# Will this change to a Trainium2 kernel pass its check?

The kernel runs 3 model parts in a row (siglip, confl, internlm) on the 8 cores of one Trainium2 chip. It is written with Tile and Bass and kept as a source tree under src/, which a build step joins into one file. The check builds it, runs it in the instruction-level simulator with the race detector on, and compares the outputs with a reference. The source before the change passes.

## The change

~~~diff
--- a/src/confl/last.py
+++ b/src/confl/last.py
@@ -77,10 +77,12 @@
         self.n = e.cf.send[i].shape[2] // 64
         self.bank = [(0 if i % 2 else 5) + j for j in range(self.n)]
         self.todo = [(j, k) for j in range(self.n) for k in range(4)]
-    def deal(self, count=None):
+    def deal(self, count=None, hidden=()):
         e, s = self.e, self.e.cf
         for j, k in self.todo[:count]:
             m = 3 * self.i + j
+            if hidden and j == 0:
+                e.nc.tensor.wait_ge(*hidden[k])
             op = e.nc.tensor.matmul(e.A.f32(self.bank[j], N), lhsT=s.f2down[:, k, m * 128 : (m + 1) * 128], rhs=s.hid[k][:, 0:N], start=k == 0, stop=k == 3)
             if k == 3:
                 self.full.append(self.pe(op))
@@ -106,21 +108,18 @@
     rs = s.rall[:].rearrange("p r t -> p (r t)")[:, 0:N]
     done = {}
     with e.tc.tile_critical(done=done):
+        ac(table(e, AF.Sqrt))
+        done[ac.at()] = aps(e.c.scrap)
         for m in range(4):
             ps = A.f32(m, N)
             nc.vector.wait_ge(pe.sem, pe(up(e, m, 1, A.f32(m, OTHERS, 64), slice(0, OTHERS))))
-            nc.scalar.wait_ge(dv.sem, dv(nc.vector.tensor_tensor(ps, ps, rs, OP.mult)))
-            ac(nc.scalar.activation(s.hid[m][:, 0:N], ps, AF.Silu, bias=bias(e, m)))
-            done[ac.at()] = aps(s.hid[m]) + banks(e, m)
-        done[ac.at()] += aps(s.cols2)
+            dv(nc.vector.tensor_tensor(ps, ps, rs, OP.mult))
         done[dv.at()] = aps(s.rall) + banks(e, 0, 1, 2, 3)
         done[pe.at()] = aps(s.f2up, s.hall1) + banks(e, 0, 1, 2, 3)
-        ac(table(e, AF.Sqrt))
-        done[ac.at()] = aps(e.c.scrap)
 def norm_ahead(e):
     nc, s, A, c = e.nc, e.cf, e.A, e.c
     pe, dv, ac = counts(e, "pe", "dv", "ac")
-    total, mean, var = A.f32(4, K, N16), A.f32(3, N16), A.f32(4, 144)[:, 128:144]
+    total, mean, var = A.f32(4, K, N16), A.f32(7, N16), A.f32(4, 144)[:, 128:144]
     rs = c.rs[:, 0:N16]
     done = {}
     with e.tc.tile_critical(done=done):
@@ -147,18 +146,22 @@
             op = nc.tensor.matmul(var, lhsT=c.ones_b[:], rhs=s.sqz[:, k, :], start=k == 0, stop=k == K - 1)
         nc.scalar.wait_ge(pe.sem, pe(op))
         nc.vector.wait_ge(ac.sem, ac(nc.scalar.activation(rs, var, AF.Sqrt, bias=c.eps[:, 1:2], scale=1.0 / D)))
+        ac(table(e, AF.Silu))
+        hidden = []
+        for m in range(4):
+            hidden.append((ac.sem, ac(nc.scalar.activation(s.hid[m][:, 0:N], A.f32(m, N), AF.Silu, bias=bias(e, m)))))
         for piece in pieces:
-            piece.deal()
+            piece.deal(hidden=hidden)
         nc.vector.wait_ge(dv.sem, dv(nc.vector.reciprocal(rs, rs)))
         nc.vector.wait_ge(dv.sem, scaled)
         nc.vector.wait_ge(dv.sem, dv(nc.vector.tensor_tensor(s.cgz[:], s.cgz[:], over(rs, K, N16), OP.mult)))
         dv(nc.vector.tensor_tensor(s.yz[:], s.cgz[:], spread(vec(s, "b_out"), N16), OP.add))
         done[dv.at()] = aps(s.yz)
-        done[ac.at()] = aps(s.cenz, s.sqz, c.rs, c.eps) + banks(e, 4)
+        done[ac.at()] = aps(s.cenz, s.sqz, c.rs, c.eps, c.scrap, s.cols2, *s.hid) + banks(e, 0, 1, 2, 3, 4)
         pieces[0].empty(dv, ac, (1,))
         pieces[1].empty(dv, ac, (0, 2))
         done[pe.at()] = aps(s.f2down, *s.hid, s.xmz, s.sqz, c.ident_b, c.ones_b) + banks(e, *range(8))
-        done[dv.at()] = pieces[0].used() + pieces[1].used() + aps(s.xz, s.cenz, s.cgz, c.rs, s.cols) + banks(e, 3, 4)
+        done[dv.at()] = pieces[0].used() + pieces[1].used() + aps(s.xz, s.cenz, s.cgz, c.rs, s.cols) + banks(e, 4)
         done[ac.at()] = pieces[0].used() + pieces[1].used()
     e.X.gather(s.zall[:], s.yz[:].rearrange("p m t -> p (m t)"), hold=True)
     for piece in pieces:
--- a/src/schedule.py
+++ b/src/schedule.py
@@ -27,7 +27,7 @@
     cf_load.vectors(e)
     il_load.vectors(e)
     cf_load.diagonals(e, range(0, 2))
-    e.stream.sent(e.sg.h0, e.sg.h1)
+    e.stream.sent(e.sg.h0)
     cf_load.weights_qkv(e)
     cf_load.weights_ffn1(e, "down")
     cache.load_keys(e, range(4, 8))
@@ -40,7 +40,7 @@
     cf_ffn.norm_first(e)
     cf_load.diagonals(e, range(2, 5))
     cache.turn_keys(e, range(0, 4), by_act=True, fill=2)
-    e.stream.sent(e.cf.h0, e.cf.h1, e.c.rs)
+    e.stream.sent(e.cf.h0)
     cf_load.weights_out(e)
     il_load.angles(e)
     cache.load_keys(e, range(8, 9))
@@ -54,7 +54,7 @@
     sg_ffn.send(e)
     cache.turn_keys(e, range(7, 9), by_act=True, fill=4)
     cf_load.diagonals(e, range(5, 8))
-    e.stream.sent(e.cf.h0, e.cf.h1)
+    e.stream.sent(e.cf.h0)
     cf_load.weights_pw1(e, 0)
     cf_load.weights_pw1(e, 1)
     cache.load_keys(e, range(9, 12))
@@ -77,28 +77,29 @@
     conv.finish(e)
     cf_ffn.norm_second(e)
     cf_ffn.residuals(e)
-    e.stream.came(e.cf.rall)
+    e.stream.sent(e.cf.h0)
+    cache.load_values(e, range(2, 3))
     sg_ffn.store(e)
     cache.turn_keys(e, (13, 12, 15, 14))
-    il_qkv.merge(e, range(5))
+    il_qkv.merge(e, range(6))
     keep_warm(e, 5, 1)
     last.ahead(e)
     last.ahead_down(e)
-    il_qkv.merge(e, range(5, 8))
+    il_qkv.merge(e, range(6, 8))
     e.stream.sent(e.cf.sendz)
     cache.load_values(e, range(0, 1))
     last.others(e)
     last.norm_ahead(e)
     e.stream.sent(e.cf.yz)
     cache.load_values(e, range(1, 2))
+    e.stream.sent(e.cf.send1)
+    cache.load_values(e, range(3, 4))
+    il_load.weights_out(e, 0)
+    il_load.weights_out(e, 1)
     il_attn.clear(e)
     keep_warm(e, 7, 0, e.il.w[7:])
 def internlm(e):
     il_qkv.qkv(e, last.Piece)
-    e.stream.sent(e.cf.send2)
-    cache.load_values(e, range(2, 4))
-    il_load.weights_out(e, 0)
-    il_load.weights_out(e, 1)
     il_attn.scores(e, lambda: last.sums(e))
     il_attn.mix(e, last.Norm)
     keep_warm(e, 2, 5)
~~~

## Review

The diff moves the four Silu activations from last.others into last.norm_ahead and moves the mean from bank 3 to bank 7. Which engine reads and writes banks 0 to 7 around these hunks, and in what order, in src/confl/last.py?

~~~text
$ cat -n src/confl/last.py | sed -n '60,139p'
60	        done[pe.at()] = aps(s.f2down, *s.hidz) + banks(e, 5, 6)
61	        out = s.sendz[:].rearrange("p c (m a j) -> p m a c j", m=8, a=2)
62	        for i in range(2):
63	            src = A.f32(5 + i, 4, 2, 8, 8)
64	            engine, count, copy = ((nc.vector, dv, nc.vector.tensor_copy), (nc.scalar, ac, nc.scalar.copy))[i]
65	            engine.wait_ge(pe.sem, pe.n - 1 + i)
66	            for a in range(2):
67	                op = copy(out[:, 4 * i : 4 * i + 4, a], src[:, :, a])
68	            count(op)
69	            done[count.at()] = aps(s.sendz)
70	            count.behind(engine)
71	            done[count.at()] = banks(e, 5 + i)
72	    e.X.scatter(s.recvz[:], s.sendz[:])
73	    nc.gpsimd.tensor_copy(s.xbz[:].rearrange("p m (a j) -> p a m j", a=2), s.recvx[:, OTHERS:8, :].rearrange("p a (m j) -> p a m j", m=K))
74	class Piece:
75	    def __init__(self, e, i, pe):
76	        self.e, self.i, self.pe, self.full = e, i, pe, []
77	        self.n = e.cf.send[i].shape[2] // 64
78	        self.bank = [(0 if i % 2 else 5) + j for j in range(self.n)]
79	        self.todo = [(j, k) for j in range(self.n) for k in range(4)]
80	    def deal(self, count=None):
81	        e, s = self.e, self.e.cf
82	        for j, k in self.todo[:count]:
83	            m = 3 * self.i + j
84	            op = e.nc.tensor.matmul(e.A.f32(self.bank[j], N), lhsT=s.f2down[:, k, m * 128 : (m + 1) * 128], rhs=s.hid[k][:, 0:N], start=k == 0, stop=k == 3)
85	            if k == 3:
86	                self.full.append(self.pe(op))
87	        self.todo = self.todo[count:] if count else []
88	    def empty(self, dv, ac, by_dve):
89	        nc, e, piece = self.e.nc, self.e, self.e.cf.send[self.i]
90	        for j, bank in enumerate(self.bank):
91	            dst, src = piece[:, 0:OTHERS, j * 64 : (j + 1) * 64], e.A.f32(bank, OTHERS, 64)
92	            if j in by_dve:
93	                nc.vector.wait_ge(self.pe.sem, self.full[j])
94	                dv(nc.vector.tensor_copy(dst, src))
95	            else:
96	                nc.scalar.wait_ge(self.pe.sem, self.full[j])
97	                ac(nc.scalar.copy(dst, src))
98	    def used(self):
99	        return aps(self.e.cf.send[self.i]) + banks(self.e, *self.bank)
100	    def scatter(self):
101	        self.e.X.claim(f"recv{self.i}")
102	        self.e.X.scatter(self.e.cf.recv[self.i][:], self.e.cf.send[self.i][:])
103	def others(e):
104	    nc, s, A = e.nc, e.cf, e.A
105	    pe, dv, ac = counts(e, "pe", "dv", "ac")
106	    rs = s.rall[:].rearrange("p r t -> p (r t)")[:, 0:N]
107	    done = {}
108	    with e.tc.tile_critical(done=done):
109	        for m in range(4):
110	            ps = A.f32(m, N)
111	            nc.vector.wait_ge(pe.sem, pe(up(e, m, 1, A.f32(m, OTHERS, 64), slice(0, OTHERS))))
112	            nc.scalar.wait_ge(dv.sem, dv(nc.vector.tensor_tensor(ps, ps, rs, OP.mult)))
113	            ac(nc.scalar.activation(s.hid[m][:, 0:N], ps, AF.Silu, bias=bias(e, m)))
114	            done[ac.at()] = aps(s.hid[m]) + banks(e, m)
115	        done[ac.at()] += aps(s.cols2)
116	        done[dv.at()] = aps(s.rall) + banks(e, 0, 1, 2, 3)
117	        done[pe.at()] = aps(s.f2up, s.hall1) + banks(e, 0, 1, 2, 3)
118	        ac(table(e, AF.Sqrt))
119	        done[ac.at()] = aps(e.c.scrap)
120	def norm_ahead(e):
121	    nc, s, A, c = e.nc, e.cf, e.A, e.c
122	    pe, dv, ac = counts(e, "pe", "dv", "ac")
123	    total, mean, var = A.f32(4, K, N16), A.f32(3, N16), A.f32(4, 144)[:, 128:144]
124	    rs = c.rs[:, 0:N16]
125	    done = {}
126	    with e.tc.tile_critical(done=done):
127	        pieces = [Piece(e, i, pe) for i in range(2)]
128	        for r in range(8):
129	            op = nc.tensor.matmul(A.f32(4, 128), lhsT=c.ident_b[:], rhs=s.recvz[:, r, :], start=r == 0, stop=r == 7)
130	        nc.vector.wait_ge(pe.sem, pe(op))
131	        xm = dv(nc.vector.scalar_tensor_tensor(s.xmz[:], total, 0.5, s.xbz[:], op0=OP.mult, op1=OP.add))
132	        dv(nc.vector.scalar_tensor_tensor(s.xz[:], total, 0.5, s.xbz[:], op0=OP.mult, op1=OP.add))
133	        done[pe.at()] = aps(s.recvz)
134	        done[dv.at()] = aps(s.xbz, s.xmz)
135	        nc.tensor.wait_ge(dv.sem, xm)
136	        for k in range(K):
137	            op = nc.tensor.matmul(mean, lhsT=c.ones_b[:], rhs=s.xmz[:, k, :], start=k == 0, stop=k == K - 1)
138	        nc.vector.wait_ge(pe.sem, pe(op))
139	        nc.vector.wait_ge(dv.sem, dv.n)
~~~

Piece 0 starts at bank 5 and Piece 1 at bank 0, and mean is written by PE at line 137 before any deal. From the diff hunk at line 147: when is mean last read, and what follows on PE, DVE and ACT?

~~~text
$ cat -n src/confl/last.py | sed -n '137,212p'
137	            op = nc.tensor.matmul(mean, lhsT=c.ones_b[:], rhs=s.xmz[:, k, :], start=k == 0, stop=k == K - 1)
138	        nc.vector.wait_ge(pe.sem, pe(op))
139	        nc.vector.wait_ge(dv.sem, dv.n)
140	        cen = dv(nc.vector.scalar_tensor_tensor(s.cenz[:], over(mean, K, N16), -1.0 / D, s.xz[:], op0=OP.mult, op1=OP.add))
141	        nc.scalar.wait_ge(dv.sem, cen)
142	        squared = ac(nc.scalar.activation(s.sqz[:], s.cenz[:], AF.Square))
143	        nc.vector.wait_ge(dv.sem, cen)
144	        scaled = dv(nc.vector.tensor_tensor(s.cgz[:], s.cenz[:], spread(vec(s, "g_out"), N16), OP.mult))
145	        nc.tensor.wait_ge(ac.sem, squared)
146	        for k in range(K):
147	            op = nc.tensor.matmul(var, lhsT=c.ones_b[:], rhs=s.sqz[:, k, :], start=k == 0, stop=k == K - 1)
148	        nc.scalar.wait_ge(pe.sem, pe(op))
149	        nc.vector.wait_ge(ac.sem, ac(nc.scalar.activation(rs, var, AF.Sqrt, bias=c.eps[:, 1:2], scale=1.0 / D)))
150	        for piece in pieces:
151	            piece.deal()
152	        nc.vector.wait_ge(dv.sem, dv(nc.vector.reciprocal(rs, rs)))
153	        nc.vector.wait_ge(dv.sem, scaled)
154	        nc.vector.wait_ge(dv.sem, dv(nc.vector.tensor_tensor(s.cgz[:], s.cgz[:], over(rs, K, N16), OP.mult)))
155	        dv(nc.vector.tensor_tensor(s.yz[:], s.cgz[:], spread(vec(s, "b_out"), N16), OP.add))
156	        done[dv.at()] = aps(s.yz)
157	        done[ac.at()] = aps(s.cenz, s.sqz, c.rs, c.eps) + banks(e, 4)
158	        pieces[0].empty(dv, ac, (1,))
159	        pieces[1].empty(dv, ac, (0, 2))
160	        done[pe.at()] = aps(s.f2down, *s.hid, s.xmz, s.sqz, c.ident_b, c.ones_b) + banks(e, *range(8))
161	        done[dv.at()] = pieces[0].used() + pieces[1].used() + aps(s.xz, s.cenz, s.cgz, c.rs, s.cols) + banks(e, 3, 4)
162	        done[ac.at()] = pieces[0].used() + pieces[1].used()
163	    e.X.gather(s.zall[:], s.yz[:].rearrange("p m t -> p (m t)"), hold=True)
164	    for piece in pieces:
165	        piece.scatter()
166	def sums(e):
167	    return f.sums(e, e.cf.recv[0:2], SUMS[0:2])
168	class Norm:
169	    def __init__(self, e, pe, dv, ac):
170	        self.e, self.pe, self.dv, self.ac = e, pe, dv, ac
171	        s = e.cf
172	        self.cen, self.cb, self.sq, self.rs = s.cen[:, :, 0:W], s.cb, s.sq[:, :, 0:W], e.c.rs[:, 0:W]
173	        self.mean, self.var = e.A.f32(7, W), e.A.f32(4, W)
174	        self.halves = ((0, 4), (4, 8))
175	    def total(self):
176	        s = self.e.cf
177	        op, _ = f.sums(self.e, s.recv[2:], SUMS[2:])
178	        self.e.nc.vector.wait_ge(self.pe.sem, self.pe(op))
179	        self.added = f.added(self.e, self.dv, s.recv, SUMS, 0.5, s.xb, [s.xm, s.xf])
180	    def center(self):
181	        nc, s, pe, dv, ac = self.e.nc, self.e.cf, self.pe, self.dv, self.ac
182	        nc.tensor.wait_ge(dv.sem, self.added[0])
183	        nc.vector.wait_ge(dv.sem, self.added[1])
184	        for k in range(K):
185	            op = nc.tensor.matmul(self.mean, lhsT=self.e.c.ones_b[:], rhs=s.xm[:, k, :], start=k == 0, stop=k == K - 1)
186	        nc.vector.wait_ge(pe.sem, pe(op))
187	        self.squares = []
188	        for a, b in self.halves:
189	            at = dv(nc.vector.scalar_tensor_tensor(self.cen[:, a:b, :], over(self.mean, 4, W), -1.0 / D, s.xf[:, a:b, :], op0=OP.mult, op1=OP.add))
190	            nc.scalar.wait_ge(dv.sem, at)
191	            self.squares.append(ac(nc.scalar.activation(self.sq[:, a:b, :], self.cen[:, a:b, :], AF.Square)))
192	    def variance(self):
193	        nc, pe, dv, ac = self.e.nc, self.pe, self.dv, self.ac
194	        for (a, b), at in zip(self.halves, self.squares):
195	            nc.tensor.wait_ge(ac.sem, at)
196	            for k in range(a, b):
197	                op = nc.tensor.matmul(self.var, lhsT=self.e.c.ones_b[:], rhs=self.sq[:, k, :], start=k == 0, stop=k == K - 1)
198	        nc.scalar.wait_ge(pe.sem, pe(op))
199	        nc.vector.wait_ge(ac.sem, ac(nc.scalar.activation(self.rs, self.var, AF.Sqrt, bias=self.e.c.eps[:, 1:2], scale=1.0 / D)))
200	        nc.vector.wait_ge(dv.sem, dv(nc.vector.reciprocal(self.rs, self.rs)))
201	        self.scaled = [dv(nc.vector.tensor_tensor(self.cb[:, a:b, :], self.cen[:, a:b, :], over(self.rs, 4, W), OP.mult)) for a, b in self.halves]
202	    def out(self, half):
203	        nc, s, dv, ac = self.e.nc, self.e.cf, self.dv, self.ac
204	        g, b = vec(s, "g_out"), vec(s, "b_out")
205	        for engine in (nc.vector, nc.scalar):
206	            engine.wait_ge(dv.sem, self.scaled[half])
207	        for k in range(4 * half, 4 * half + 4):
208	            o, x, gain, add = s.yT[:, k, :], self.cb[:, k, :], g[:, k : k + 1], b[:, k : k + 1]
209	            if k % 4 < 2:
210	                dv(nc.vector.tensor_scalar(o, x, gain, add, op0=OP.mult, op1=OP.add))
211	            else:
212	                ac(nc.scalar.activation(o, x, AF.Identity, bias=add, scale=gain))
~~~

Mean is last read at line 140 and PE passes line 145 only after squared, which ACT starts after cen, so Piece 0's bank 7 write is ordered. Hazards named: memory under values 2 and 3 loaded earlier, dropped h1 and rs waits, merge(6) order, hid and banks 0-3 across criticals. From the diff's stream.sent and load_values: where are these set?

~~~text
$ grep -rnE 'def (sent|came|load_values|weights_out|merge|table|counts|weights_ffn1|load_keys|store|clear|keep_warm|qkv)\b|stream\.(sent|came)|tile_critical\(self|Stream\(|class Stream|vt\b|values' src
src/main.py:23:        self.stream = Stream(tc)
src/schedule.py:20:    e.stream.sent(e.sg.mixs)
src/schedule.py:30:    e.stream.sent(e.sg.h0, e.sg.h1)
src/schedule.py:43:    e.stream.sent(e.cf.h0, e.cf.h1, e.c.rs)
src/schedule.py:57:    e.stream.sent(e.cf.h0, e.cf.h1)
src/schedule.py:69:    e.stream.sent(e.cf.mixs)
src/schedule.py:80:    e.stream.came(e.cf.rall)
src/schedule.py:88:    e.stream.sent(e.cf.sendz)
src/schedule.py:89:    cache.load_values(e, range(0, 1))
src/schedule.py:92:    e.stream.sent(e.cf.yz)
src/schedule.py:93:    cache.load_values(e, range(1, 2))
src/schedule.py:98:    e.stream.sent(e.cf.send2)
src/schedule.py:99:    cache.load_values(e, range(2, 4))
src/internlm/attn.py:49:def clear(e):
src/internlm/cache.py:3:def load_keys(e, chunks):
src/internlm/cache.py:32:def load_values(e, chunks):
src/internlm/load.py:13:def weights_out(e, half):
src/internlm/qkv.py:4:def merge(e, ks):
src/internlm/qkv.py:7:    slots = {k % 2: s.tmp[k % 2] for k in ks}.values()
src/internlm/qkv.py:17:def qkv(e, Piece):
src/internlm/out.py:28:def store(e):
src/common/proj.py:66:def store(e, out, every, queue="sync"):
src/common/stream.py:2:class Stream:
src/common/stream.py:21:    def sent(self, *tiles):
src/common/stream.py:24:    def came(self, *tiles):
src/common/order.py:25:def counts(e, *names):
src/common/order.py:27:def table(e, func):
src/common/order.py:34:def keep_warm(e, bank, n, ahead=()):
src/common/exchange.py:11:    def sent(self, every, mine):
src/common/exchange.py:34:                    self.cc.wait_inc(sem, sum(t.peer_dma_mask.bit_count() for t in to.values()), acquire=[every])
src/confl/attn.py:16:            def values():
src/confl/attn.py:19:            return values
src/confl/conv.py:71:        def product(g, values):
src/confl/conv.py:82:        values = scaled(0, 1)
src/confl/conv.py:84:        product(0, values)
src/confl/load.py:47:def weights_ffn1(e, part):
src/confl/load.py:52:def weights_out(e):
src/confl/qkv.py:23:def qkv(e):
src/confl/out.py:6:def store(e):
src/build.py:68:        self.imports = list(dict.fromkeys([m for m, _, _ in self.names.values()] + list(self.modules.values())))
(44 lines in all)
~~~

The list puts sent and came at src/common/stream.py:21 and 24, load_values at src/internlm/cache.py:32 and merge at src/internlm/qkv.py:4. What do sent and came add to the next loads, and would dropping h1 or rs, as the diff does, leave a load's memory unguarded?

~~~text
$ cat -n src/common/stream.py | sed -n '1,50p'
1	RINGS = {"sync": 16, "scalar": 2, "gpsimd": 4}
2	class Stream:
3	    def __init__(self, tc):
4	        self.tc, self.turn = tc, dict.fromkeys(RINGS, 0)
5	        self.ring = {q: [tc.alloc_semaphore(f"load_{q}{i}") for i in range(n)] for q, n in RINGS.items()}
6	    def load(self, tile, parts, queue="sync"):
7	        sem = self.ring[queue][self.turn[queue] % RINGS[queue]]
8	        self.turn[queue] += 1
9	        with self.tc.tile_critical(done={(sem, 16 * len(parts)): [tile[:]]}):
10	            for out, src in parts:
11	                getattr(self.tc.nc, queue).dma_start(out=out, in_=src).then_inc(sem, 16)
12	    def whole(self, *items, queue="sync"):
13	        for tile, src in items:
14	            self.load(tile, [(tile[:], src)], queue)
15	    def rows(self, rows, parts):
16	        at, items = 0, []
17	        for vec, n, w in parts:
18	            items.append((rows[at : at + n, 0:w], vec.rearrange("(a b) -> a b", b=w)))
19	            at += n
20	        self.load(rows, items)
21	    def sent(self, *tiles):
22	        sync = self.tc.nc.sync
23	        sync.clobber_nop([sync.lower_ap(t[:]) for t in tiles])
24	    def came(self, *tiles):
25	        sync = self.tc.nc.sync
26	        sync.keepalive_nop([sync.lower_ap(t[:]) for t in tiles])
27	def blocks(ap):
28	    return ap.rearrange("(k p) f -> p k f", p=128)
~~~

The list puts the loads behind the diff in src/internlm/cache.py and src/internlm/load.py and the tiles of each part are likely laid out elsewhere. From the diff's load_values, weights_out, h1, send1 and rall: which lines place the tiles in memory?

~~~text
$ grep -rnE '\b(sg|cf|il|s)\.?.*(place|tile)\(|def (place|plan|at|over|under|reuse)\b|"(v|vals|values|rall|send[0-9z]*|recv[0-9z]*|h[01]|hid[0-9z]*|hall1|yz|f2down|f2up|w_out|wo)"' src
src/internlm/load.py:12:    e.stream.load(s.wqkv, [(s.wqkv[:, :, a : a + w], blocks(i["internlm_w_" + n])) for n, a, w in (("q", 0, 256), ("k", 256, 128), ("v", 384, 128))])
src/common/norm.py:4:def over(row, K, W):
src/common/arena.py:23:    def place(self, name, shape, dtype, offset):
src/common/arena.py:29:        return Placed({k: self.place(prefix + k, s, d, o) for k, (o, s, d) in plan.items()})
src/common/order.py:20:    def at(self, n=None):
src/common/attn.py:78:        (mo, 4 * len(groups)): aps(*tensors["send"]),
src/confl/attn.py:31:        "qk": [s.q0, s.q1, s.k], "small": s.small, "send": [s.mixs],
src/confl/plan.py:19:    "wo": (W_C + 6144, [128, K, 1024], BF),
src/confl/plan.py:24:    "f2up": (W_C, [128, K, 512], BF),
src/confl/plan.py:25:    "f2down": (W_C + 8192, [128, 4, 1024], BF),
src/confl/plan.py:31:    "h0": (ACT + 7840, [128, 4, W], BF),
src/confl/plan.py:32:    "h1": (ACT + 8352, [128, 4, W], BF),
src/confl/plan.py:34:    "hall1": (ACT + 13312, [128, 8, 4 * W], BF),
src/confl/plan.py:36:    "rall": (ACT + 18432, [128, 8, W], F32),
src/confl/plan.py:49:    "v": (ACT + 40960, [128, 4, 2, 65], BF),
src/confl/plan.py:67:    "recvz": (W_B + 2048, [128, 8, 128], BF),
src/confl/plan.py:69:    "sendz": (MID + 4096, [128, 8, 128], BF),
src/confl/plan.py:75:    "yz": (MID + 30464, [128, K, 16], BF),
src/confl/plan.py:82:ARRIVALS = ("mixr", "hall0", "hall1", "rall", "recv0", "recv1", "recv2", "recvx", "recvz", "halo", "zall", "yall")
src/build.py:47:        self.prefix = "" if name == "src.main" else name.removeprefix("src.").replace(".", "_") + "__"
src/build.py:181:    def place(name):
src/siglip/attn.py:46:        "qk": [s.q0, s.q1, s.k0, s.k1], "small": s.top, "send": [s.mixs],
src/siglip/plan.py:10:    "wo": (W_A + 7776, [128, K, 1152], BF),
src/siglip/plan.py:19:    "v": (ACT + 31744, [128, 4, 2, 73], BF),
src/siglip/plan.py:32:    "rall": (ACT + 5760, [128, 8, W], F32),
src/siglip/plan.py:35:    "hall1": (ACT + 13312, [128, 8, 5 * W], BF),
src/siglip/plan.py:36:    "h0": (ACT + 18432, [128, 4, W], BF),
src/siglip/plan.py:37:    "h1": (ACT + 18944, [128, 5, W], BF),
src/siglip/plan.py:47:ARRIVALS = ("mixr", "hall0", "hall1", "rall", "recv0", "recv1", "recv2", "yall")
~~~

stream.py lines 21 to 26 show that sent and came add sync nops on tiles, while a load at lines 6 to 11 declares its own tile. Placed names come from src/common/arena.py:23. From the diff's load_values and weights_out: where does internlm place values, output weights, tmp and w?

~~~text
$ cat -n src/internlm/plan.py | sed -n '1,60p'
1	from src.common.arena import BF, CONST, F32, KT, MID, W_A, W_B, W_C
2	OLD = W_A + 32768
3	PLAN = {
4	    "rows": (MID + 11520, [128, 128], BF),
5	    "cols": (CONST + 5952, [128, 16], F32),
6	    "cos": (CONST + 1824, [128, 64], BF),
7	    "sin": (CONST + 1952, [128, 64], BF),
8	    "wqkv": (OLD, [128, 16, 512], BF),
9	    **{f"wo{h}": (W_C + 16384 + 4096 * h, [128, 8, 256], BF) for h in range(2)},
10	    **{f"KT{c}": (KT + 2048 * c, [128, 8, 128], BF) for c in range(16)},
11	    **{f"V{c}": (W_A + 8192 * c, [128, 8, 512], BF) for c in range(4)},
12	    "z": (MID + 2048, [128, 8, 128], BF),
13	    "sq": (MID + 4096, [128, 8, 128], BF),
14	    "rowsz": (MID + 6144, [128, 1024], BF),
15	    "mall": (OLD, [128, 8, 256], BF),
16	    "qr": (OLD + 4096, [128, 3, 128], F32),
17	    "t1": (OLD + 5632, [128, 3, 128], F32),
18	    "t2": (OLD + 7168, [128, 3, 128], F32),
19	    "small": (OLD + 8704, [128, 128], F32),
20	    "vb": (OLD + 9216, [128, 128], BF),
21	    "qT": (OLD + 9472, [128, 2, 128], BF),
22	    "st": (OLD + 9984, [128, 2, 128], F32),
23	    "pf": (OLD + 11008, [128, 2, 128], F32),
24	    "pb": (OLD + 12032, [128, 2, 128], BF),
25	    "R": (MID + 16384, [128, 32, 4, 8], BF),
26	    "pdiag": (OLD + 13056, [128, 128, 2], BF),
27	    "mixT": (OLD + 13568, [128, 256], BF),
28	    "yall": (W_B + 4096, [128, 8, 256], BF),
29	    **{f"w{k}": (W_B + 8192 + 1024 * k, [128, 512], BF) for k in range(8)},
30	    **{f"tmp{i}": (MID + 8192 + 2048 * i, [128, 512], F32) for i in range(2)},
31	}
32	ARRIVALS = ("mall", "yall")
~~~

Placed names in confl, siglip and internlm carry raw offsets, set through src/common/arena.py:23. From that line and the diff's moved loads: does Tile track two placed tiles that overlap in bytes?

~~~text
$ cat -n src/common/arena.py | sed -n '1,45p'
1	from concourse import mybir
2	BF, F32 = mybir.dt.bfloat16, mybir.dt.float32
3	SIZE = {BF: 2, F32: 4}
4	BASE = 16512
5	TOTAL = 212_800
6	CONST = 0
7	W_A = 6144
8	W_B = 55872
9	W_C = 72256
10	KT = 96832
11	MID = 129600
12	ACT = 160320
13	def nbytes(shape, dtype):
14	    n = SIZE[dtype]
15	    for d in shape[1:]:
16	        n *= d
17	    return n
18	class Arena:
19	    def __init__(self, nc):
20	        self.nc, self.placed = nc, {}
21	        self.slab = nc.alloc_sbuf_tensor("slab", [128, TOTAL + 32], mybir.dt.uint8)
22	        self.bank = [nc.alloc_psum_tensor(f"bank{i}", [128, 512], F32) for i in range(8)]
23	    def place(self, name, shape, dtype, offset):
24	        end = offset + nbytes(shape, dtype)
25	        assert offset % 32 == 0 and end <= TOTAL, (name, offset, end)
26	        self.placed[name] = (offset, end)
27	        return self.nc.alloc_sbuf_tensor_at(name, list(shape), dtype, offset=BASE + offset)
28	    def place_all(self, plan, prefix=""):
29	        return Placed({k: self.place(prefix + k, s, d, o) for k, (o, s, d) in plan.items()})
30	    def f32(self, b, *shape):
31	        return view(self.bank[b][:], shape)
32	    def bf(self, b, *shape):
33	        return view(self.bank[b][:].bitcast(BF), shape)
34	class Placed:
35	    def __init__(self, tensors):
36	        self.__dict__.update(tensors)
37	        for k, t in tensors.items():
38	            if k[-1].isdigit() and k.rstrip("0123456789") + "0" in tensors:
39	                self.__dict__.setdefault(k.rstrip("0123456789"), []).append(t)
40	def view(ap, shape):
41	    n = 1
42	    for d in shape:
43	        n *= d
44	    ap = ap[:, 0:n]
45	    if len(shape) == 1:
~~~

The earlier list put load_values at src/internlm/cache.py:32. From the diff's load_values calls for chunks 2 and 3: which tile does each chunk fill, on which queue, and what does the load declare?

~~~text
$ cat -n src/internlm/cache.py | sed -n '1,50p'
1	from src.common.order import aps, banks, busy, sems
2	CHUNKS, RUN, GROUP = 16, 8, 4
3	def load_keys(e, chunks):
4	    past = e.ins["internlm_k_past"].rearrange("b o s e -> (b o s) e")
5	    for c in chunks:
6	        e.stream.whole((e.il.KT[c], past[c * 1024 : c * 1024 + 1024, :].rearrange("(p j) e -> p j e", j=RUN)))
7	def turn_keys(e, chunks, by_act=False, fill=0):
8	    nc, A = e.nc, e.A
9	    pe, dv, ac = sems(e, "pe", "dv", "ac")
10	    for c in chunks:
11	        kt, bank = e.il.KT[c], 6 + c % 2
12	        on_act = by_act or c % 2
13	        who = ac if on_act else dv
14	        done = {(pe, 1): aps(e.c.ident_b) + banks(e, bank), (who, 1): [kt[:], *banks(e, bank)]}
15	        if fill:
16	            done[(pe, 2)] = aps(e.c.ones_b) + banks(e, 5)
17	        with e.tc.tile_critical(done=done):
18	            ps = A.bf(bank, 8, 128)
19	            for j in range(RUN):
20	                op = nc.tensor.transpose(ps[:, j, :], kt[:, j, :], e.c.ident_b[:])
21	            op.then_inc(pe, 1)
22	            if fill:
23	                busy(e, 5, fill).then_inc(pe, 1)
24	            dst = kt[:].rearrange("p b (j a) -> p j b a", j=RUN)
25	            src = ps.rearrange("p j (b a) -> p j b a", b=8)
26	            if on_act:
27	                nc.scalar.wait_ge(pe, 1)
28	                nc.scalar.copy(dst, src).then_inc(ac, 1)
29	            else:
30	                nc.vector.wait_ge(pe, 1)
31	                nc.vector.tensor_copy(dst, src).then_inc(dv, 1)
32	def load_values(e, chunks):
33	    past = e.ins["internlm_v_past"].rearrange("(t b) o (i q) e -> t (b o i) (q e)", b=GROUP, q=GROUP)
34	    for c in chunks:
35	        e.stream.load(e.il.V[c], [(e.il.V[c][:, m, :], past[8 * c + m]) for m in range(8)])
~~~

cache.py line 35 fills V[c] whole on sync, and plan.py line 11 puts V2 at W_A + 16384 to 24576, V3 up to 32768; overlap tracking was not shown. The diff loads V2 before sg_ffn.store. Which siglip tiles, from the plan whose yall is in ARRIVALS, lie in W_A + 16384 to 24576?

~~~text
$ cat -n src/siglip/plan.py | sed -n '1,48p'
1	from src.common.arena import ACT, BF, CONST, F32, KT, MID, W_A
2	from src.siglip.config import FF, K, LEFT, W
3	PLAN = {
4	    "rows": (KT + 27648, [128, 128], BF),
5	    "cols": (CONST + 1824, [128, 49], F32),
6	    "rowsu": (KT + 31648, [6, 128], BF),
7	    "up": (CONST + 2048, [128, 6], F32),
8	    "b16": (CONST + 5920, [128, 9], BF),
9	    **{f"wqkv{j}": (W_A + 2592 * j, [128, K, 144], BF) for j in range(3)},
10	    "wo": (W_A + 7776, [128, K, 1152], BF),
11	    "wup": (W_A + 28512, [128, K, FF], BF),
12	    "wdown": (W_A + 37728, [128, 4, 1152], BF),
13	    "wupx": (KT + 27904, [128, K, 2 * LEFT], BF),
14	    "wdownx": (MID + 23040, [LEFT, 2, 1152], BF),
15	    **{f"xin{t}": (KT + 2304 * t, [128, 1152], BF) for t in range(4)},
16	    "xn": (KT + 9216, [128, 4, 1152], BF),
17	    "hT": (KT + 18432, [128, K, 512], BF),
18	    **{n: (ACT + 27648 + 1024 * i, [128, 512], BF) for i, n in enumerate(("q0", "q1", "k0", "k1"))},
19	    "v": (ACT + 31744, [128, 4, 2, 73], BF),
20	    "P": (KT + 9216, [128, 5, 512], BF),
21	    "PT": (ACT + 36000, [128, 2, 4, 512], BF),
22	    "small": (ACT + 51584, [128, 64], F32),
23	    "top": (ACT + 51840, [128, 16], F32),
24	    "mixs": (ACT + 44512, [64, 8, 144], BF),
25	    "mixr": (ACT + 46816, [64, 8, 144], BF),
26	    "xo": (ACT + 49120, [64, 1152], BF),
27	    "mixT": (ACT, [128, K, W], BF),
28	    "ga16": (ACT + 51424, [128, 2, K], BF),
29	    "ga": (ACT + 51488, [128, 2, K], F32),
30	    "x1": (ACT + 1152, [128, K, W], F32),
31	    "xb": (ACT + 3456, [128, K, W], F32),
32	    "rall": (ACT + 5760, [128, 8, W], F32),
33	    "sq": (ACT + 8064, [128, K, W], BF),
34	    "hall0": (ACT + 9216, [128, 8, 4 * W], BF),
35	    "hall1": (ACT + 13312, [128, 8, 5 * W], BF),
36	    "h0": (ACT + 18432, [128, 4, W], BF),
37	    "h1": (ACT + 18944, [128, 5, W], BF),
38	    **{f"hid{m}": (ACT + 19584 + 1024 * m, [128, 512], BF) for m in range(4)},
39	    "hidx": (ACT + 23680, [LEFT, 2, W], BF),
40	    "xm": (ACT + 24704, [128, K, W], BF),
41	    **{f"send{i}": (ACT + 27648 + 3072 * i, [128, 8, 192], BF) for i in range(3)},
42	    **{f"recv{i}": (ACT + 36864 + 3072 * i, [128, 8, 192], BF) for i in range(3)},
43	    "yT": (ACT + 47264, [128, K, W], BF),
44	    "yn": (ACT + 50432, [128, 576], BF),
45	    "yall": (W_A, [128, 8, 576], BF),
46	}
47	ARRIVALS = ("mixr", "hall0", "hall1", "rall", "recv0", "recv1", "recv2", "yall")
~~~

Siglip yall takes W_A to W_A + 9216 (8 x 576 x 2 bytes), below V2's W_A + 16384, so sg_ffn.store reads no V2 byte. Still open: V2, V3, wo0, wo1 and w5 against confl tiles. From confl/plan.py in the earlier list: which confl tiles lie in those ranges, and where is hid?

~~~text
$ cat -n src/confl/plan.py | sed -n '1,80p'
1	from src.common.arena import ACT, BF, CONST, F32, MID, W_A, W_B, W_C
2	from src.confl.config import K, PAD, W, WW
3	PLAN = {
4	    "rows": (MID + 8448, [128, 128], BF),
5	    "rows2": (MID + 11776, [128, 128], BF),
6	    "bpw": (CONST + 768, [128, 16], F32),
7	    "rows3": (MID + 8704, [128, 128], BF),
8	    "cst": (MID + 8960, [128, 2, 4, 32], BF),
9	    "rep": (MID + 9472, [128, 2, 4, 128], BF),
10	    "cols": (CONST + 2432, [128, 128], F32),
11	    "cols2": (CONST + 2944, [128, 36], F32),
12	    "b16": (CONST + 5664, [128, 128], BF),
13	    "taps": (CONST + 3104, [128, 120], F32),
14	    "cos": (CONST + 3584, [128, 512], BF),
15	    "sin": (CONST + 4608, [128, 512], BF),
16	    "f1up": (W_B, [128, K, 512], BF),
17	    "f1down": (W_B + 8192, [128, 4, 1024], BF),
18	    "wqkv": (W_C, [128, K, 384], BF),
19	    "wo": (W_C + 6144, [128, K, 1024], BF),
20	    "pw1a": (W_A + 16384, [128, 4, 2048], BF),
21	    "pw1b": (W_A + 32768, [128, 4, 2048], BF),
22	    "pw2a": (W_B, [128, 4, 1024], BF),
23	    "pw2b": (W_B + 8192, [128, 4, 1024], BF),
24	    "f2up": (W_C, [128, K, 512], BF),
25	    "f2down": (W_C + 8192, [128, 4, 1024], BF),
26	    **{f"diag{k}": (MID + 3840 * k, [128, 15, 128], BF) for k in range(8)},
27	    "xf": (ACT, [128, K, W], F32),
28	    "xb": (ACT + 2048, [128, K, W], F32),
29	    "cen": (ACT + 4096, [128, K, WW], F32),
30	    "sq": (ACT + 6592, [128, K, WW], BF),
31	    "h0": (ACT + 7840, [128, 4, W], BF),
32	    "h1": (ACT + 8352, [128, 4, W], BF),
33	    "hall0": (ACT + 9216, [128, 8, 4 * W], BF),
34	    "hall1": (ACT + 13312, [128, 8, 4 * W], BF),
35	    **{f"hid{m}": (ACT + 22528 + 1024 * m, [128, 512], BF) for m in range(4)},
36	    "rall": (ACT + 18432, [128, 8, W], F32),
37	    "xm": (ACT + 50432, [128, K, W], BF),
38	    "cb": (ACT + 51456, [128, K, W], BF),
39	    **{f"send{i}": (ACT + 27648 + 3072 * i, [128, 8, 192 if i < 2 else 128], BF) for i in range(3)},
40	    **{f"recv{i}": (ACT + 36864 + 3072 * i, [128, 8, 192 if i < 2 else 128], BF) for i in range(3)},
41	    "hs": (ACT + 20480, [128, 2, K, PAD], F32),
42	    "halo": (ACT + 22528, [128, 2, K, PAD], F32),
43	    "qraw": (ACT + 27648, [128, 2, 512], BF),
44	    "k": (ACT + 29696, [128, 512], BF),
45	    "q0": (ACT + 30720, [128, 512], BF),
46	    "q1": (ACT + 48416, [128, 512], BF),
47	    "t1": (ACT + 31744, [128, 2, 512], BF),
48	    "t2": (ACT + 36864, [128, 2, 512], BF),
49	    "v": (ACT + 40960, [128, 4, 2, 65], BF),
50	    "P": (ACT + 9216, [128, 5, 512], BF),
51	    "small": (ACT + 20928, [128, 64], F32),
52	    "PT": (ACT + 31744, [128, 2, 4, 526], BF),
53	    "mixs": (ACT + 42016, [78, 8, 128], BF),
54	    "vT": (ACT + 44064, [128, 512], BF),
55	    "mixr": (ACT + 45088, [78, 8, 128], BF),
56	    "mixT": (ACT + 21184, [128, K, WW], BF),
57	    "xw": (ACT + 31744, [128, K, WW], F32),
58	    "xa": (ACT + 34240, [128, K, WW], F32),
59	    "sig": (ACT + 36736, [128, K, WW], F32),
60	    **{f"u{g}": (ACT + 39232 + 640 * g, [128, 4, WW], BF) for g in range(2)},
61	    "cv": (ACT + 27648, [128, K, W], F32),
62	    "hn": (ACT + 29696, [128, 4, W], BF),
63	    **{f"us{i}": (ACT + 40480 + 512 * i, [128, 4, W], BF) for i in range(2)},
64	    "xaw": (ACT + 22528, [128, K, WW], BF),
65	    **{f"hw{i}": (ACT + 25024 + 640 * i, [128, 4, WW + 1], BF) for i in range(2)},
66	    "recvx": (W_B, [128, 8, 64], F32),
67	    "recvz": (W_B + 2048, [128, 8, 128], BF),
68	    "xs": (MID + 2048, [128, 8, 64], F32),
69	    "sendz": (MID + 4096, [128, 8, 128], BF),
70	    **{f"hidz{m}": (MID + 6144 + 256 * m, [128, 128], BF) for m in range(4)},
71	    "xz": (MID + 7168, [128, K, 16], F32),
72	    "cenz": (MID + 7680, [128, K, 16], F32),
73	    "cgz": (MID + 29696, [128, K, 16], F32),
74	    "sqz": (MID + 30208, [128, K, 16], BF),
75	    "yz": (MID + 30464, [128, K, 16], BF),
76	    "xmz": (ACT + 46080, [128, K, 16], BF),
77	    "xbz": (ACT + 46336, [128, K, 16], F32),
78	    "yT": (ACT + 25600, [128, K, W], BF),
79	    "zall": (MID, [128, 8, 128], BF),
80	    "yall": (MID + 8192, [128, 6, 512], BF),
~~~

V2 and V3 share bytes with confl pw1a (W_A + 16384 to 32768), wo0 and wo1 with confl wo up to W_C + 22528, w5 with pw2b; hid shares none with rall or the z tiles. From the diff's merge, store, load and hidden waits: which lines last read pw1a, wo and pw2b, and what do merge and store touch?

~~~text
$ grep -rnE 'pw1|pw2|s\.wo\b|s\.tmp|slots|for k in ks|il\.w\b|s\.w\[|proj\.store|dma_start|e\.c\.scrap|scrap\[|def (finish|ahead|ahead_down|residuals|weights_pw)|s\.yn\b|\bevery\[' src
src/schedule.py:58:    cf_load.weights_pw1(e, 0)
src/schedule.py:59:    cf_load.weights_pw1(e, 1)
src/schedule.py:70:    cf_load.weights_pw2(e, 0)
src/schedule.py:71:    cf_load.weights_pw2(e, 1)
src/schedule.py:95:    keep_warm(e, 7, 0, e.il.w[7:])
src/internlm/qkv.py:7:    slots = {k % 2: s.tmp[k % 2] for k in ks}.values()
src/internlm/qkv.py:8:    done = {(ac, len(ks)): aps(s.wqkv, s.cols, *slots), (dv, len(ks)): aps(s.wqkv, s.cols, *slots, *[s.w[k] for k in ks])}
src/internlm/qkv.py:11:            tmp = s.tmp[k % 2][:]
src/internlm/qkv.py:16:            nc.vector.scalar_tensor_tensor(s.w[k][:], s.wqkv[:, k, :], s.cols[:, k : k + 1], tmp, op0=OP.mult, op1=OP.add).then_inc(dv, 1)
src/internlm/qkv.py:33:            for k in ks:
src/internlm/qkv.py:34:                op = nc.tensor.matmul(A.f32(bank, b - a), lhsT=s.z[:, k, :], rhs=s.w[k][:, a:b], start=k == 0, stop=k == 7)
src/internlm/out.py:15:    e.X.on_first("scalar", lambda: e.nc.scalar.dma_start(out=e.outs[1][384:512, :], in_=e.il.rowsz[:]))
src/internlm/out.py:20:    with e.tc.tile_critical(done={(pe, 1): aps(s.mall, *s.wo) + banks(e, 1), (dv, 1): aps(s.yall, s.rowsz) + banks(e, 1)}):
src/internlm/out.py:22:            op = nc.tensor.matmul(ps, lhsT=s.mall[:, k // 2, (k % 2) * 128 : (k % 2) * 128 + 128], rhs=s.wo[k // 8][:, k % 8, :], start=k == 0, stop=k == 15)
src/internlm/out.py:27:    e.X.to_first(*((every[:], every[:, 0, :]) for every in (e.cf.yall, s.yall)))
src/internlm/out.py:29:    e.X.on_first("sync", lambda: e.nc.sync.dma_start(out=e.outs[2][:, :], in_=e.il.yall[:].rearrange("p r f -> p (r f)")))
src/common/proj.py:70:            getattr(e.nc, queue).dma_start(out=out[:, c * F : (c + 1) * F].rearrange("(r p) f -> p r f", p=64), in_=every[64 * c : 64 * c + 64, :, :])
src/common/stream.py:11:                getattr(self.tc.nc, queue).dma_start(out=out, in_=src).then_inc(sem, 16)
src/common/order.py:28:    return e.nc.scalar.activation(e.c.scrap[:, 1:2], e.c.scrap[:, 0:1], func)
src/common/attn.py:10:    width, slots = windows[0][4], P.shape[1]
src/common/attn.py:31:        if i >= slots:
src/common/attn.py:32:            nc.scalar.wait_ge(tt, i - slots + 1)
src/common/attn.py:33:        nc.scalar.activation(P[:, i % slots, :], scores(i), AF.Exp, bias=nm[:, i : i + 1]).then_inc(pp, 1)
src/common/attn.py:40:            op = nc.tensor.transpose(pt[:, kt, :], P[:, i % slots, kt * 128 : (kt + 1) * 128], e.c.ident_b[:])
src/common/attn.py:60:    def finish(h):
src/common/consts.py:28:    nc.gpsimd.memset(c.scrap[:], 1.0)
src/common/exchange.py:31:                        every[:, r, :], mine, remote_sem=sem, pid=to[r].peer_pid, routing_id=to[r].peer_routing_id, dma_engine_mask=to[r].peer_dma_mask
src/common/exchange.py:67:            self.gather(every[:], mine[:].rearrange("p k t -> p (k t)"))
src/confl/proj.py:16:    proj.project(e, K, WW, [s.wo], s.xw, s.xa, s.xaw, [0, 1, 2, 3], used, recv=s.mixr[:].rearrange("p r f -> p (r f)"), bias=bv, src=s.mixT)
src/confl/config.py:10:VEC = ("g_f1", "b_f1", "b_f1down", "g_a", "b_a", "b_o", "g_c", "b_c", "g_dw", "b_dw", "b_pw2", "g_f2", "b_f2", "b_f2down", "g_out", "b_out")
src/confl/config.py:12:VEC2 = (("b_pw1", 16), ("b_v", 8), ("b_f1up", 4), ("b_f2up", 4), ("b_q", 1), ("b_k", 1))
src/confl/config.py:13:COL2 = {"b_pw1": 0, "b_v": 16, "b_f1up": 24, "b_f2up": 28, "b_q": 32, "b_k": 33, "b_vln": 34}
src/confl/last.py:22:def ahead(e):
src/confl/last.py:47:def ahead_down(e):
src/confl/last.py:119:        done[ac.at()] = aps(e.c.scrap)
src/confl/plan.py:20:    "pw1a": (W_A + 16384, [128, 4, 2048], BF),
src/confl/plan.py:21:    "pw1b": (W_A + 32768, [128, 4, 2048], BF),
src/confl/plan.py:22:    "pw2a": (W_B, [128, 4, 1024], BF),
src/confl/plan.py:23:    "pw2b": (W_B + 8192, [128, 4, 1024], BF),
src/confl/conv.py:30:        po(nc.gpsimd.tensor_tensor(s.xb[:], s.xa[:, :, PAD : PAD + W], norm.spread(vec(s, "b_pw2"), W), OP.add))
(61 lines in all)
~~~

Nothing shows the last pw1a, wo and pw2b reads; those stay open. merge counts len(ks) at qkv.py:8, and proj.py:70 reads yall. Still open from the hidden waits: ACT reads banks 0 to 3 that DVE wrote in the earlier critical. How does the library order accesses across tile_critical blocks and reused addresses, and what does done promise?

~~~text
$ grep -rnE 'tile_critical|clobber_nop|keepalive_nop|alloc_sbuf_tensor_at|done: *dict|done=' docs
(library or docs, not printed)
~~~

With done=, Tile holds a body's instruction for prior work on the tensors it touches, and makes any subsequent access that depends on how the body used a listed tile wait for the listed value, or for all of them if the tile stands under several keys. Beyond the body and where it begins or ends, tensors that alloc_sbuf_tensor_at put on shared bytes under different names are ordered like one tensor; between a body's own instructions Tile adds no waits. Merge's inner waits and the last pw1a, wo and pw2b reads were not read. Does the changed kernel build, run and match?

## Verdict

1. The Silus move into norm_ahead, mean moves to bank 7, values and output weights load earlier, and six slices merge before last.ahead.
2. Lines 112-113 had ACT wait for DVE's product. Now banks 0-3 cross a section edge: done lists them under DVE and PE, and by the docs subsequent accesses that depend on how the body used a listed tile wait for the listed values. Closed.
3. Inside, hid lost the edge. PE now waits for hidden[0..3] in Piece 0's j=0 matmuls, ahead of Piece 1's writes from bank 0 (line 78), so ACT's reads are over. Closed.
4. Bank 7: DVE reads mean at line 140; ACT's Square waits for cen, and PE waits for squared at line 145 before Piece 0 writes. ACT's Silus read banks that DVE multiplied in others and follow Square and Sqrt, which wait for DVE's cen and PE's variance; none of this waits for a deal, so these waits form no cycle. Closed.
5. siglip's yall ends at W_A + 9216 and V2 starts at W_A + 16384, so the load ahead of sg_ffn.store spares what it reads. Closed.
6. V2 and V3 alias pw1a, wo0 and wo1 alias confl wo, w5 aliases pw2b. Tile orders accesses to aliases from one section to another, but the last readers were not read. Open; likely earlier in the schedule.
7. The changed nops (stream.py:21-26) leave each load's own tile declared. Merge's inner waits were not read. Open, weighed as small.
8. An overwritten live tile weighs most; step 5 rules out the nearest case.

Forecast: passes.

## The check

~~~text
tile_stack_siglip_confl_internlm.py: 37 modules, 2108 lines
Relative error of output 0 in the simulator: 3.686e-03
Relative error of output 1 in the simulator: 5.297e-03
Relative error of output 2 in the simulator: 6.355e-03
1 passed
~~~

## What the pass rests on

The check passed with the changed kernel. Plan lines 35, 42 and 64 start hid0, halo and xaw at ACT + 22528, so a matmul that ran ahead of Silu would read older bytes. Which lines of src write hid, halo and xaw, and so through which tensor were hid0's bytes last written?

~~~text
$ grep -rnE '\bxaw\b|\bhalo\b|s\.hid\b|\.hid\[|hidden' src
src/schedule.py:53:    cf_qkv.halo(e)
src/schedule.py:114:    read = (*i.V, *i.wo, *i.KT, *i.w, i.mixT, i.mall, c.recv0, c.recv1, c.recv2, c.recvx, c.recvz, c.zall, c.halo, c.mixr)
src/confl/proj.py:10:    nc.gpsimd.tensor_tensor(s.xw[:, :, 0:PAD], s.halo[:, 0, :, :], norm.spread(bo, PAD), OP.add)
src/confl/proj.py:11:    nc.gpsimd.tensor_tensor(s.xw[:, :, PAD + W : WW], s.halo[:, 1, :, :], norm.spread(bo, PAD), OP.add)
src/confl/proj.py:14:    used = {"src": [s.mixr, s.mixT], "x": [s.xw], "cols": [s.cols2], "out": [s.xa], "copy": [s.xaw]}
src/confl/proj.py:16:    proj.project(e, K, WW, [s.wo], s.xw, s.xa, s.xaw, [0, 1, 2, 3], used, recv=s.mixr[:].rearrange("p r f -> p (r f)"), bias=bv, src=s.mixT)
src/confl/last.py:25:    hidden, z, o = [A.f32(b, 2, 2, 64)[:, i] for b in (4, 7) for i in range(2)], slice(OTHERS, 8), slice(0, OTHERS)
src/confl/last.py:30:            up(e, m, 0, hidden[m], z)
src/confl/last.py:33:        made = [pe(up(e, m, 1, hidden[m], z)) for m in range(4)]
src/confl/last.py:80:    def deal(self, count=None, hidden=()):
src/confl/last.py:84:            if hidden and j == 0:
src/confl/last.py:85:                e.nc.tensor.wait_ge(*hidden[k])
src/confl/last.py:86:            op = e.nc.tensor.matmul(e.A.f32(self.bank[j], N), lhsT=s.f2down[:, k, m * 128 : (m + 1) * 128], rhs=s.hid[k][:, 0:N], start=k == 0, stop=k == 3)
src/confl/last.py:150:        hidden = []
src/confl/last.py:152:            hidden.append((ac.sem, ac(nc.scalar.activation(s.hid[m][:, 0:N], A.f32(m, N), AF.Silu, bias=bias(e, m)))))
src/confl/last.py:154:            piece.deal(hidden=hidden)
src/confl/last.py:160:        done[ac.at()] = aps(s.cenz, s.sqz, c.rs, c.eps, c.scrap, s.cols2, *s.hid) + banks(e, 0, 1, 2, 3, 4)
src/confl/last.py:163:        done[pe.at()] = aps(s.f2down, *s.hid, s.xmz, s.sqz, c.ident_b, c.ones_b) + banks(e, *range(8))
src/confl/plan.py:42:    "halo": (ACT + 22528, [128, 2, K, PAD], F32),
src/confl/plan.py:64:    "xaw": (ACT + 22528, [128, K, WW], BF),
src/confl/plan.py:82:ARRIVALS = ("mixr", "hall0", "hall1", "rall", "recv0", "recv1", "recv2", "recvx", "recvz", "halo", "zall", "yall")
src/confl/conv.py:18:            op = nc.tensor.matmul(mean, lhsT=c.ones_b[:], rhs=s.xaw[:, k, :], start=k == 0, stop=k == K - 1)
src/confl/conv.py:28:        done[dv.at()] = aps(s.xaw) + banks(e, 4)
src/confl/conv.py:58:        done[pe.at()] = aps(s.pw1a, s.pw1b, s.hw0, s.hw1, s.xaw, s.sq, c.ones_b) + banks(e, 0, 1, 2, 3, 4, 5)
src/confl/ffn.py:28:    f.up(e, s.hall, s.rall, K, s.f1up, FF, s.cols2[:, b : b + 4], AF.Silu, s.hid, [s.cols2])
src/confl/ffn.py:29:    f.down(e, s.hid, FF, s.f1down, s.send, s.recv)
src/confl/qkv.py:7:def halo(e):
src/confl/qkv.py:11:    e.X.neighbours(*(x[:].rearrange("p s k t -> p s (k t)") for x in (s.halo, s.hs)))
src/siglip/ffn.py:36:    f.up(e, s.hall, s.rall, K, s.wup, FF, s.up[:, 0:4], AF.Gelu_apprx_tanh, s.hid, [s.up])
src/siglip/ffn.py:39:    f.down(e, s.hid, FF, s.wdown, s.send, s.recv)
~~~

The list answered for hid and xaw: hid is written at src/confl/ffn.py:28 and last.py:152, while src/confl/proj.py:16 names xaw, which shares ACT + 22528, as its copy. conv.py:18 reads xaw. No other PE wait on the four Silus was printed in norm_ahead. What does the check report if lines 84 and 85 are taken away?

The PE wait at last.py:84-85 guards hid0 to hid3, which ACT now writes in the same body where PE reads them; Tile adds no waits between a body's own instructions. Without it, PE goes on from the variance matmuls at once, while ACT still has Sqrt, the table operation and four Silus to do. The first Piece 0 matmul should then read bytes at ACT + 22528 that xaw likely wrote last, so the check on reads should stop the run.

~~~diff
--- a/src/confl/last.py
+++ b/src/confl/last.py
@@ -81,8 +81,6 @@
         e, s = self.e, self.e.cf
         for j, k in self.todo[:count]:
             m = 3 * self.i + j
-            if hidden and j == 0:
-                e.nc.tensor.wait_ge(*hidden[k])
             op = e.nc.tensor.matmul(e.A.f32(self.bank[j], N), lhsT=s.f2down[:, k, m * 128 : (m + 1) * 128], rhs=s.hid[k][:, 0:N], start=k == 0, stop=k == 3)
             if k == 3:
                 self.full.append(self.pe(op))
~~~

Bad read: the build should succeed, and in the run a PE matmul at last.py line 84 should read hid0 before Silu has written it, likely reported as potentially conflicting with another tensor, likely xaw.

~~~text
tile_stack_siglip_confl_internlm.py: 37 modules, 2106 lines
E   concourse.bass_interp.WorkerFailure: Worker process crashed during simulation: 1 (exit code 1), 4 (exit code 1), 5 (exit code 1), 6 (exit code 1), 7 (exit code 1), 8 (exit code 1)
E   Worker 1 raised RuntimeError: Attempt to read data for sbuf tensor timed_kernel/cf_hid0_199 (id: 112) accessed memory that's potentially conflicting with
E     - timed_kernel/cf_xaw_237 (debug: Some(OpDebugInfo(OpDebugInfoData { op_name: None, tensorizer_id: None, filename: Some("tile_stack_siglip_confl_internlm.py"), lineno: Some(30), bass_funcname: Some("common_arena__Arena.place"), kernel_name: Some("test_tile_stack_siglip_confl_internlm:timed_kernel"), 
E    [len(self.mem_ids) = 224]
E   caused by RuntimeError: in instruction I-4306: OpDebugInfo(OpDebugInfoData { op_name: None, tensorizer_id: None, filename: Some("tile_stack_siglip_confl_internlm.py"), lineno: Some(1054), bass_funcname: Some("confl_last__Piece.deal"), kernel_name: Some("test_tile_stack_siglip_confl_internlm:timed_kernel"), 
E   (The other workers' errors are in this exception's `raised`, and on stderr.)
1 failed
~~~

## Why

In src/confl/last.py the changed norm_ahead writes hid0 to hid3 by four ACT Silus, and PE reads them in Piece.deal within one tile_critical body. Tile puts no waits among such a body's instructions (02-tile.md, Critical sections). The ac waits at lines 84-85 put each j == 0 matmul behind its Silu. Without those two lines, worker 1 stopped in Piece.deal: its read of cf_hid0 found memory potentially conflicting with cf_xaw, which shares ACT + 22528 in src/confl/plan.py. With them, the check passed. The runs do not isolate the earlier loads, changed sync nops, earlier merge or the mean's move to bank 7. To carry away: norm_ahead's deals held with the Silus in the earlier section others, as before the change, or with ac waits inside norm_ahead, and failed with the Silus in norm_ahead and those waits removed.

Read before the verdict: src/confl/last.py:60-139, src/confl/last.py:137-212, src/common/stream.py:1-50, src/internlm/plan.py:1-60, src/common/arena.py:1-45, src/internlm/cache.py:1-50, src/siglip/plan.py:1-48, src/confl/plan.py:1-80.
